# Will this change to a Trainium2 kernel pass its check?

The kernel runs 3 model parts in a row (falcon, hunyuan, whisper) on the 8 cores of one Trainium2 chip. It is written with Tile and Bass and kept as a source tree under src/, which a build step joins into one file. The check builds it, runs it in the instruction-level simulator with the race detector on, and compares the outputs with a reference. The source before the change passes.

## The change

~~~diff
--- a/src/common/arena.py
+++ b/src/common/arena.py
@@ -11,7 +11,6 @@
         return f"{name}_{self.serial}"
     def tile(self, name, shape, dtype, offset):
         assert offset + bytes_of(shape, dtype) <= END, (name, shape, offset)
-        print("TILE", self._name(name), shape, offset, bytes_of(shape, dtype))
         return self.sbuf.tile(list(shape), dtype, name=self._name(name), offset=offset)
     def bank(self, name, shape, dtype, bank):
         return self.psum.tile(list(shape), dtype, name=self._name(name), offset=BANK * bank)
--- a/src/common/layout.py
+++ b/src/common/layout.py
@@ -50,10 +50,12 @@
     mean=(3,), var=(4,), gps=(5, 6, 5), bps=(7,), xps=(6, 7),
     up=(0, 1, 2, 3, 4, 5), dn=(0, 1, 2, 3, 4, 0, 1, 2, 3, 4, 0, 1, 2, 3, 4, 0, 1, 0),
 )
-WHISPER = dict(memT=R1, w_up=R0, w_down=R0 + 12800, w_coO=R0 + 25600, w_coC=R0 + 28160)
-WHISPER_EARLY = EARLY + [(R4 + 9280, R4 + 17856), (R1 + 25344, R3)]
-WHISPER_BESIDE = [(R3, E2), (R1 + 15360, R1 + 16896), (R5, R5 + 11072), (R4 + 17856, R0), (R0 + 31744, R5)]
-WHISPER_BEHIND = [(R1 + 16896, R1 + 25344), (R0 + 29440, R0 + 31744), (R4, R4 + 9280), (R2, R2 + 16896), (R2 + 19712, R1)]
+WHISPER = dict(memT=R1, w_up=R0, w_down=R2, w_coO=R0 + 22528, w_coC=R0 + 25088)
+WHISPER_EARLY = EARLY + [(R4 + 9280, R4 + 17856)]
+WHISPER_BESIDE = [(R3, E2), (R1 + 15360, R1 + 16896), (R5, R5 + 11072), (R4 + 17856, R0), (R0 + 31744, R5),
+                  (R1 + 25344, R3), (R0 + 16896, R0 + 22528)]
+WHISPER_BEHIND = [(R1 + 16896, R1 + 25344), (R0 + 26368, R0 + 31744), (R0 + 12800, R0 + 16896), (R4, R4 + 9280),
+                  (R2 + 12800, R2 + 16896), (R2 + 19712, R1)]
 WHISPER_KEPT = WHISPER_BESIDE + WHISPER_BEHIND
 WHISPER_BANKS = dict(
     lnA=(5,), hT=(7, 5), b_qkv=(2,), xres=(3,), qk=(6,), v=(7,),
@@ -83,7 +85,7 @@
     ffn = _of(HUNYUAN, w_up=16896, part=8448, w_down=16896, gate=5632, hid=9216, t4=6336, xb=2112, u3=4608,
               recv=33792, cAll=16896, rall=3072, x2tok=2112)
     _apart("whisper's first weights beside hunyuan's ffn", ffn + HUNYUAN_KEPT + WHISPER_EARLY)
-    down = _of(HUNYUAN, part=8448, w_down=16896, hid=9216, t4=6336, recv=33792, x2tok=2112)
+    down = _of(HUNYUAN, part=8448, w_down=16896, hid=9216, t4=5632, o=2112, recv=33792, x2tok=2112)
     down += _of(WHISPER, memT=15360)
     _apart("whisper's first stages beside hunyuan's down projection", down + HUNYUAN_KEPT + WHISPER_EARLY + WHISPER_BESIDE)
     late = _of(WHISPER, memT=15360, w_up=12800, w_down=12800, w_coO=2560, w_coC=1280)
--- a/src/hunyuan/ffn.py
+++ b/src/hunyuan/ffn.py
@@ -6,10 +6,9 @@
 from src.hunyuan.config import D, HALF, HT, KT, NT, SL
 def alloc_ffn(k):
     k.hid = k.at("hid", [128, HT, NT, 128], BF)
-    k.part = k.ring("part", [128, D], BF, 3)
     k.u3 = k.ring("u3", [128, 8, HALF], F32, 3)
     k.t4 = k.ring("t4", [128, 4, SL], F32, 2)
-    k.o = k.ring("o", [128, SL], BF, 2)
+    k.o = k.ring("o", [128, SL], BF, NT)
 @scoped
 def prepare_up(k, k0, k1):
     nc = k.nc
@@ -55,14 +54,16 @@
     def chunk(self, tt, c):
         k, nc = self.k, self.k.nc
         if c == 0:
-            self.parts[tt] = k.part.next()
+            at = ("part", 2816 * tt) if tt < 3 else ("recv", 2816 * (tt - 3))
+            self.parts[tt] = k.at(at[0], [128, D], BF, "part", plus=at[1])
         part, cols = self.parts[tt], slice(512 * c, min(512 * c + 512, D))
         d = k.bank("dn", [128, 512], F32)[:, 0:cols.stop - cols.start]
         k.wdn.moving(nc, d, lambda ht: k.hid[:, ht, tt, :], cols)
         def out():
             copy(nc, ACT, part[:, cols], d)
             if cols.stop == D:
-                k.exchange.broadcast(k.recv[tt][:], part[:], rearrange="R p (S n) -> S p R n", sizes={"n": SL})
+                how = dict(rearrange="R p (S n) -> S p R n", sizes={"n": SL})
+                k.exchange.broadcast(k.recv[tt][:], part[:], "down", **how)
         return out
     def tile(self, tt):
         with self.k.nc.named_scope(f"down_tile{tt}"):
@@ -78,10 +79,12 @@
             nc.vector.tensor_tensor(t4[:, 1, :], t4[:, 0, :], k.gsl[:], ALU.mult)
             nc.vector.tensor_tensor(o[:], t4[:, 1, :], k.x2tok[:, tt, :], ALU.add)
             if tt == 0:
-                k.outg[tt].share(k.exchange, o[:])
+                k.outg[tt].share(k.exchange, o[:], "down")
                 k.outg[tt].store(nc.sync, k.out[block(tt), :])
             else:
-                k.outg[tt].to_rank0(k.exchange, o[:], own=True)
+                k.outg[tt].to_rank0(k.exchange, o[:], own=True, group="down")
+    def settle(self):
+        self.k.exchange.settle("down")
     def store(self, *tts):
         k = self.k
         with k.nc.named_scope("down_store"):
--- a/src/schedule.py
+++ b/src/schedule.py
@@ -17,7 +17,7 @@
     hunyuan.to_x2(h)
     hunyuan.ffn_up(h, load_next=lambda: load_whisper(w))
     tiles = [*hunyuan.down_tiles(h), *whisper.receive_tiles(w)]
-    program.exchange.open(Block(tiles, 12 + 20))
+    program.exchange.open(Block(tiles, 13 + 20))
     whisper.take_rows(w, h.outg[0])
     whisper.start(w)
     down = Down(h)
--- a/src/whisper/plan.py
+++ b/src/whisper/plan.py
@@ -113,6 +113,7 @@
     spread_cq(k)
     run("K40")
     swap_k(k, 0, 4)
+    down.settle()
     run("T50 T51 K41")
     cross_q(k)
     run("K50 K51 M4 v_bias", load=False)
~~~

## Review

The change moves the down-projection part tiles to fixed offsets, widens the ring named o, regroups exchange broadcasts under the name down and moves Whisper weight offsets. At which byte offsets do the Hunyuan and Whisper tiles lie, and which regions do R0 to R5, E2 and EARLY name?

~~~text
$ cat -n src/common/layout.py | sed -n '1,80p'
1	KB = 1024
2	END = 207 * KB + 512
3	SHARED = (209920, END)
4	FALCON = dict(
5	    w_up0=0, w_up1=16 * KB,
6	    x_late=0,
7	    h_in=16 * KB,
8	    w_o=32 * KB,
9	    mix_in=48 * KB,
10	    outbuf=32 * KB,
11	    own=76 * KB,
12	    h2=64 * KB,
13	    x2=80 * KB,
14	    mix_src=88 * KB,
15	    x=92 * KB, xn=100 * KB, h=108 * KB, w_qkv=124 * KB, v=148 * KB, ka=153 * KB, qa=161 * KB, pt=169 * KB,
16	    mix=181 * KB, junk=182 * KB,
17	    w_up2=92 * KB, w_up3=108 * KB, w_down1=124 * KB, w_down2=140 * KB, recv=156 * KB, part=168 * KB,
18	    rest=181 * KB,
19	)
20	FALCON_KEPT = [(189 * KB, SHARED[0])]
21	FALCON_BANKS = dict(acc=(0, 1), s0=(2,), s1=(3,), st=(4,), pv=(6, 7))
22	R4 = 0
23	R0 = R4 + 24640
24	R5 = R0 + 32768
25	E1 = R5 + 13824
26	R2 = E1 + 21440
27	R1 = R2 + 34144
28	R3 = R1 + 30976
29	E2 = R3 + 16896
30	E3 = E2 + 23904
31	HUNYUAN = dict(
32	    wmod01=R2, bm01r=R2 + 11264, wqkv=R2 + 16896, bqkvr=R2 + 28512, cond=R2 + 29568, hrows=R2 + 29920,
33	    hT=R2, xh=R3, wmod2=R3 + 11264,
34	    w_o=R1, w_cq=R0, w_co=R2, qT=R4, kT=R4 + 3072, V=R4 + 6144, pt=R4 + 8288, mix=R4 + 22112,
35	    memx=R5, memT=R5 + 4096, wckv=R5 + 8192,
36	    wmod345=R0, p=R4, cpt=R4 + 4096, mix2=R4 + 7168, mix2T=R4 + 9984, q2=R4 + 12096, x2b=R4 + 13632, csq=R4 + 15744,
37	    qc=R5, cT=R5 + 3072, x2rows=R5 + 5184, rall=R5 + 8000, x2tok=R5 + 11072, cAll=R3,
38	    w_up=R1, part=R1 + 16896, w_down=R0, gate=R0 + 16896, hid=R0 + 22528,
39	    t4=R4, o=R4 + 5632, xb=R4 + 7168, u3=R4 + 17856, recv=R2, outg=R2 + 16896,
40	)
41	EARLY = [(E1, R2), (E2, E3)]
42	HUNYUAN_KEPT = [(E3, SHARED[0])]
43	HUNYUAN_BANKS = dict(
44	    condT=(5,), modps=(6, 7, 3), b01ps=(5,), bqkvps=(6,), turnh=(7,), turnv=(6,),
45	    tp=(0, 1, 2), qk=(3, 4), vv=(5, 6), tq=(7,),
46	    se=(0, 1, 2, 3, 4, 5, 0, 1, 2, 0, 1, 5), s=(0, 1), st=(2, 4), row=(7,), pv=(6,),
47	    ttp=(0, 1), kv=(4, 5), tkn=(6,),
48	    xot=(1, 2), mxt=(3,), acc=(0, 1, 2),
49	    cacc=(0, 1), cs=(3, 4, 7, 3, 0, 1, 4, 7), css=(2,), ctp=(5,), cpv=(6,), m2t=(2,), coacc=(0, 1, 7),
50	    mean=(3,), var=(4,), gps=(5, 6, 5), bps=(7,), xps=(6, 7),
51	    up=(0, 1, 2, 3, 4, 5), dn=(0, 1, 2, 3, 4, 0, 1, 2, 3, 4, 0, 1, 2, 3, 4, 0, 1, 0),
52	)
53	WHISPER = dict(memT=R1, w_up=R0, w_down=R0 + 12800, w_coO=R0 + 25600, w_coC=R0 + 28160)
54	WHISPER_EARLY = EARLY + [(R4 + 9280, R4 + 17856), (R1 + 25344, R3)]
55	WHISPER_BESIDE = [(R3, E2), (R1 + 15360, R1 + 16896), (R5, R5 + 11072), (R4 + 17856, R0), (R0 + 31744, R5)]
56	WHISPER_BEHIND = [(R1 + 16896, R1 + 25344), (R0 + 29440, R0 + 31744), (R4, R4 + 9280), (R2, R2 + 16896), (R2 + 19712, R1)]
57	WHISPER_KEPT = WHISPER_BESIDE + WHISPER_BEHIND
58	WHISPER_BANKS = dict(
59	    lnA=(5,), hT=(7, 5), b_qkv=(2,), xres=(3,), qk=(6,), v=(7,),
60	    qkT=(5,), qkcT=(7,), s=(6, 5, 7), sPT=(6,), smix=(5,),
61	    memT=(0, 1), kv=(2, 3, 4), kv_late=(6, 7),
62	    x=(5, 6), gram=(7,),
63	    cqrows=(0,), cqgb=(5,), cq=(7,), cqT=(7,), cqcT=(5,),
64	    cs=(0, 3), PT=(0, 3, 1, 4), norm=(0,), co=(2,), coc=(5,),
65	    upgb=(4,), x2t=(7,), up=(0, 1, 2, 3, 4), dn=(7, 5, 0), ln3=(6,), red=(4,),
66	)
67	def _apart(what, spans):
68	    spans = sorted(spans)
69	    for (_, end), (start, _) in zip(spans, spans[1:]):
70	        assert end <= start, (what, end, start)
71	def _of(places, **sizes):
72	    return [(places[key], places[key] + size) for key, size in sizes.items()]
73	def check():
74	    for kept in (FALCON_KEPT, HUNYUAN_KEPT + EARLY, WHISPER_KEPT + WHISPER_EARLY):
75	        _apart("spans of a layer", kept + [SHARED])
76	    down = _of(FALCON, w_up0=32 * KB, outbuf=32 * KB, h2=12 * KB, own=3 * KB, x2=8 * KB, w_down1=32 * KB,
77	               recv=24 * KB, rest=8 * KB)
78	    first = _of(HUNYUAN, wmod01=11264, bm01r=5632, wqkv=11616, bqkvr=1056, cond=352, hrows=192)
79	    _apart("hunyuan's first weights beside falcon's down phase", down + FALCON_KEPT + first)
80	    x = [(FALCON["outbuf"], FALCON["outbuf"] + 24 * KB)]
~~~

The layout lines showed recv at R2, part at R1 + 16896 and o at R4 + 5632. How do at, ring and keep in the arena place a tile?

~~~text
$ cat -n src/common/arena.py | sed -n '1,62p'
1	from src.common.base import bytes_of
2	from src.common.layout import END
3	BANK = 2048
4	class Arena:
5	    def __init__(self, tc, stack):
6	        self.sbuf = stack.enter_context(tc.sbuf_pool(name="arena", bufs=1))
7	        self.psum = stack.enter_context(tc.psum_pool(name="banks", bufs=1))
8	        self.serial = 0
9	    def _name(self, name):
10	        self.serial += 1
11	        return f"{name}_{self.serial}"
12	    def tile(self, name, shape, dtype, offset):
13	        assert offset + bytes_of(shape, dtype) <= END, (name, shape, offset)
14	        print("TILE", self._name(name), shape, offset, bytes_of(shape, dtype))
15	        return self.sbuf.tile(list(shape), dtype, name=self._name(name), offset=offset)
16	    def bank(self, name, shape, dtype, bank):
17	        return self.psum.tile(list(shape), dtype, name=self._name(name), offset=BANK * bank)
18	class Frame:
19	    def __init__(self, arena, spans):
20	        self.arena, self.spans = arena, [list(span) for span in spans]
21	    def take(self, size):
22	        for span in self.spans:
23	            if span[0] + size <= span[1]:
24	                span[0] += size
25	                return span[0] - size
26	        raise MemoryError(f"{size} bytes, left: {self.spans}")
27	    def tile(self, name, shape, dtype):
28	        return self.arena.tile(name, shape, dtype, self.take(bytes_of(shape, dtype)))
29	class Ring:
30	    def __init__(self, arena, name, shape, dtype, offset=0, n=1, banks=None):
31	        self.arena, self.name, self.shape, self.dtype = arena, name, shape, dtype
32	        self.offset, self.banks, self.turn = offset, banks, 0
33	        self.n = n if banks is None else len(banks)
34	    def next(self):
35	        k, self.turn = self.turn % self.n, self.turn + 1
36	        if self.banks is not None:
37	            return self.arena.bank(self.name, self.shape, self.dtype, self.banks[k])
38	        return self.arena.tile(self.name, self.shape, self.dtype, self.offset + k * bytes_of(self.shape, self.dtype))
39	class Memory:
40	    def __init__(self, arena, places, kept, banks, **frames):
41	        self.arena, self.places, self.banks = arena, places, banks
42	        self.kept = Frame(arena, kept)
43	        self.frames = {name: Frame(arena, spans) for name, spans in frames.items()}
44	        self.taken = dict.fromkeys(banks, 0)
45	    def at(self, key, shape, dtype, name=None, plus=0):
46	        return self.arena.tile(name or key, shape, dtype, self.places[key] + plus)
47	    def keep(self, name, shape, dtype, frame=None):
48	        return self.frame(frame).tile(name, shape, dtype)
49	    def frame(self, name):
50	        return self.kept if name is None else self.frames[name]
51	    def ring(self, key, shape, dtype, n=1, frame=None):
52	        if key in self.banks:
53	            return Ring(self.arena, key, shape, dtype, banks=self.banks[key])
54	        if key in self.places:
55	            return Ring(self.arena, key, shape, dtype, self.places[key], n)
56	        return Ring(self.arena, key, shape, dtype, self.frame(frame).take(n * bytes_of(shape, dtype)), n)
57	    def bank(self, key, shape, dtype, at=None, name=None):
58	        if at is None:
59	            banks = self.banks[key]
60	            at = banks[self.taken[key] % len(banks)]
61	            self.taken[key] += 1
62	        return self.arena.bank(name or key, shape, dtype, at)
~~~

The diff shows Down.settle called between swap_k and run of T50, which lies in the Whisper plan. In which order does src/whisper/plan.py run the Hunyuan chunks and tiles among its own units and loads?

~~~text
$ cat -n src/whisper/plan.py | sed -n '1,80p'
1	from src.common.base import BF, F32, NC
2	from src.common.handover import Rows
3	from src.whisper.background import background, swap_k, swap_v
4	from src.whisper.config import CW, D, HF, NF, NK, T, TC
5	from src.whisper.context import core_registers, keep_warm
6	from src.whisper.cross_attn import (
7	    co_projection, cross_mix, cross_norm, cross_out, cross_q, cross_q_tiles, cross_qc_tile, cross_scores,
8	    cross_softmax, cross_spread, cross_transpose, fold_cq, gather_cmix, spread_cq, swap_cq,
9	)
10	from src.whisper.loads import late_weights, load_rest
11	from src.whisper.mlp import exchange_partials, final_residual, fold_up, gather_output, mlp, reduce_columns
12	from src.whisper.project import o_projection, residual, residual_columns
13	from src.whisper.self_attn import (
14	    gather_mixC, gather_mixO, evacuate_qk, evacuate_v, ln1_normalize, ln1_transpose, project_qkv, self_mix,
15	    self_mix_transpose, self_scores, self_softmax, self_transposes, self_transposes_c, swap_c,
16	)
17	from src.whisper.vectors import constants, feature_columns, late_constants, more_constants, qkv_bias, row_tables
18	def take_rows(k, rows):
19	    k.x = rows.view(D, tokens=slice(0, T))
20	def receive_tiles(k):
21	    k.qkc_in = k.keep("qkc_in", [T, 2, 32], BF)
22	    k.cqc = k.keep("cqc", [T, 64], BF)
23	    k.MO = k.keep("MO", [128, NC, T], BF)
24	    k.MC = k.keep("MC", [128, 2, T], BF)
25	    k.X1 = k.keep("X1", [128, NK, T], BF)
26	    k.kx = k.keep("kx", [128, HF], BF)
27	    k.kco = k.keep("kco", [128, HF], BF)
28	    k.kcr = k.keep("kcr", [128, HF], BF)
29	    k.vr = k.keep("vr", [128, NF, 192], BF)
30	    k.vo = k.keep("vo", [128, NF, 128], BF)
31	    k.CO = k.keep("CO", [128, NC, T], BF)
32	    k.CM = k.keep("CM", [64, NC, TC], BF)
33	    k.X2 = k.keep("X2", [128, NK, T], BF)
34	    k.ST1 = k.keep("ST1", [T, NC, 2])
35	    k.ST2 = k.keep("ST2", [T, NC, 2])
36	    k.Y3 = k.keep("Y3", [128, NK * T], BF)
37	    k.OUT = Rows(k.keep("OUT", [T, NC, CW], BF))
38	    shared = [
39	        k.qkc_in, k.cqc, k.MO, k.MC, k.X1, k.kx, k.kcr, k.vr, k.vo, k.CO, k.CM, k.X2, k.ST1, k.ST2, k.Y3, k.OUT,
40	    ]
41	    k.first += [t[:] for t in shared if t is not k.OUT]
42	    return shared
43	def start(k):
44	    k.nc.scalar.preload_act_table_set("natural_log_exp_and_others")
45	    core_registers(k)
46	    constants(k)
47	def to_x1(k, down):
48	    k.bg = background(k)
49	    k.bg.units.update(down.units)
50	    run, warm = k.bg.run, lambda n, bank=4: keep_warm(k, n, bank)
51	    down.tile(0)
52	    down.tile(1)
53	    k.lnA, out = feature_columns(k, k.rowsA, "lnA", "lnA", F32)
54	    out()
55	    qkv_bias(k)
56	    down.finish(0)
57	    load_rest(k)
58	    down.tile(2)
59	    down.finish(1)
60	    more_constants(k)
61	    down.tile(3)
62	    ln1_normalize(k)
63	    run("D40 D41")
64	    ln1_transpose(k)
65	    run("D42")
66	    out = residual_columns(k)
67	    project_qkv(k, 0)
68	    project_qkv(k, 1)
69	    out()
70	    down.finish(2)
71	    evacuate_qk(k)
72	    swap_c(k)
73	    project_qkv(k, 2)
74	    self_transposes(k)
75	    run("T00 T01")
76	    self_scores(k, 0)
77	    self_scores(k, 1)
78	    evacuate_v(k)
79	    run("k_bias K00a K01a D50")
80	    self_softmax(k, 0)
~~~

What stands from line 80 of src/whisper/plan.py on, before and after the point where settle is inserted?

~~~text
$ cat -n src/whisper/plan.py | sed -n '80,159p'
80	    self_softmax(k, 0)
81	    self_softmax(k, 1)
82	    self_mix_transpose(k, (0, 1))
83	    self_mix(k, (0, 1))
84	    gather_mixO(k)
85	    run("K00b D51")
86	    self_transposes_c(k)
87	    run("T10")
88	    self_scores(k, 2)
89	    run("T11 D52")
90	    self_softmax(k, 2)
91	    run("K01b T20")
92	    self_mix_transpose(k, (2,))
93	    self_mix(k, (2,))
94	    gather_mixC(k)
95	    row_tables(k)
96	    late_constants(k)
97	    run("K10 K11 T21")
98	    down.finish(3)
99	    down.store(1, 2, 3)
100	    run("M0 own K20")
101	    k.res1 = residual(k, k.xb, 4, 0, "res1")
102	    o_projection(k, lambda: run("K21 T30"), lambda: run("T31"))
103	def to_cross_mix(k, down):
104	    bg, run, warm = k.bg, k.bg.run, lambda n, bank: keep_warm(k, n, bank)
105	    run("norms K30")
106	    down.finish(4)
107	    run("T40 K31")
108	    fold_cq(k)
109	    down.finish(5)
110	    down.store(4, 5)
111	    bg.loads += late_weights(k)
112	    run("T41 M2")
113	    spread_cq(k)
114	    run("K40")
115	    swap_k(k, 0, 4)
116	    run("T50 T51 K41")
117	    cross_q(k)
118	    run("K50 K51 M4 v_bias", load=False)
119	    swap_cq(k)
120	    cross_q_tiles(k)
121	    bg.settle()
122	    swap_k(k, 4, 6)
123	    k.kv = "kv_late"
124	    k.res2 = residual(k, k.x1f, 5, 2, "res2", more=6)
125	    run("V00 V01 V10 V11")
126	    bg.settle()
127	    swap_v(k, 0, 2)
128	    cross_scores(k, 0)
129	    cross_qc_tile(k)
130	    cross_softmax(k, 0)
131	    def value(f, load=True):
132	        run("V%d0 V%d1" % (f, f), load=load)
133	        bg.settle()
134	        swap_v(k, f, f + 1)
135	    value(2)
136	    cross_scores(k, 1)
137	    cross_softmax(k, 1)
138	    k.nc.scalar.preload_act_table_set("gelu_apprx_tanh_and_others")
139	    value(3)
140	    value(4, load=False)
141	    cross_norm(k, 0)
142	    value(5, load=False)
143	    cross_transpose(k, 0, 0)
144	    cross_transpose(k, 1, 0)
145	    cross_transpose(k, 0, 1)
146	    cross_transpose(k, 1, 1)
147	    warm(1, 6)
148	    cross_mix(k, [(g, f) for g in range(2) for f in range(4)] + [(0, 4), (1, 4)])
149	    cross_norm(k, 1)
150	    cross_spread(k)
151	    warm(1, 6)
152	    cross_mix(k, [(0, 5), (1, 5)], last=True)
153	    cross_out(k)
154	    gather_cmix(k)
155	def to_output(k):
156	    keep_warm(k, 6, 6)
157	    fold_up(k, (0, 1, 2))
158	    co_projection(k, lambda: keep_warm(k, 2, 3))
159	    fold_up(k, (3, 4))
~~~

The diff moves w_down of Whisper to R2 and w_coO and w_coC inside R0. Which loads fill these weights in src/whisper/loads.py?

~~~text
$ cat -n src/whisper/loads.py | sed -n '1,51p'
1	from src.common.base import BF, NC
2	from src.common.stream import Load
3	from src.common.vectors import rows_load, side_by_side
4	from src.common.weights import Weight, rows_along
5	from src.whisper.config import CW, D, NF, NK, NM, UP
6	def weight(k, name, cols, per=None, n=NK, **how):
7	    return Weight(k, name, rows_along(k.ins[name][:, :], n), n, cols, per, **how)
8	def load_first(k):
9	    ins, early = k.ins, "early"
10	    k.w_qkv = [weight(k, "w_" + n, CW, frame=early) for n in "qkv"]
11	    k.w_ck = weight(k, "w_ck", 320, 5, frame=early)
12	    k.mem = [k.ahead(f"mem{f}", [128, D], BF) for f in range(NF)]
13	    k.w_cv = weight(k, "w_cv", 320, 5, frame=early)
14	    k.w_oO = k.ahead("w_oO", [128, NC, CW], BF)
15	    k.w_oC = k.ahead("w_oC", [128, 2, CW], BF)
16	    k.w_cq = weight(k, "w_cq", CW, frame=early)
17	    memr = ins["mem"][:, :].rearrange("(f p) d -> p f d", p=128)
18	    wo = ins["w_o"][:, :].rearrange("(i r) c -> r i c", r=320)
19	    mid = ins["w_o"][:, :].rearrange("(i r) c -> i r c", r=320)[:, 128:192].rearrange("i (s q) c -> i s (q c)", q=2)
20	    def mem(*fs):
21	        return [Load(k.mem[f], [(k.mem[f][:], memr[:, f])]) for f in fs]
22	    w_o = [Load(k.w_oO, [(k.w_oO[:, 0::2], wo[0:128]), (k.w_oO[:, 1::2], wo[192:320])])]
23	    w_o += [Load(k.w_oC, [(k.w_oC[:].rearrange("p q c -> p (q c)"), mid)])]
24	    w_qkv = [w.load(0) for w in k.w_qkv]
25	    k.rest = [mem(3, 4), w_o + mem(5), k.w_cq.loads() + k.w_cv.loads()]
26	    k.first += [load.tile[:] for load in [*w_qkv, *k.w_ck.loads(), *k.w_cq.loads(), *k.w_cv.loads()]]
27	    k.stream.section("whisper", [vectors(k), w_qkv, mem(0) + k.w_ck.loads(), mem(1, 2)])
28	def load_rest(k):
29	    k.stream.section("whisper_rest", k.rest)
30	def vectors(k):
31	    rows = [
32	        ("rowsA", D, ("g_a", "b_a")), ("rowsB", D, ("g_c", "b_c", "g_m", "b_m")),
33	        ("rowsO", CW, ("b_o", "b_co", "b_down")), ("b_ck", 320, ("b_ck",)), ("b_cv", 320, ("b_cv",)),
34	        ("b_cq", CW, ("b_cq",)), ("b_up", UP, ("b_up",)),
35	    ]
36	    loads = []
37	    for name, width, inputs in rows:
38	        tile = k.ahead(name, [len(inputs), width], BF)
39	        setattr(k, name, tile)
40	        loads.append(rows_load(k, tile, inputs))
41	    k.b_qkv = k.ahead("b_qkv", [1, 3 * CW], BF)
42	    return loads + [side_by_side(k, k.b_qkv, ("b_q", "b_k", "b_v"), CW)]
43	def late_weights(k):
44	    k.w_coO = k.at("w_coO", [128, NC, CW], BF)
45	    k.w_coC = k.at("w_coC", [64, 4, CW], BF)
46	    wco = k.ins["w_co"][:, :].rearrange("(i r) c -> r i c", r=320)
47	    k.w_up = weight(k, "w_up", UP, 1, whole=True)
48	    k.w_down = weight(k, "w_down", D, 1, NM, whole=True)
49	    co = [Load(k.w_coO, [(k.w_coO[:, 0::2], wco[0:128])]), Load(k.w_coO, [(k.w_coO[:, 1::2], wco[192:320])])]
50	    co += [Load(k.w_coC, [(k.w_coC[:], wco[128:192])])]
51	    return co + k.w_up.loads() + k.w_down.loads(split=2)
~~~

The diff places part 3 to 5 at recv plus 2816 per tile, and the plan calls late_weights after finish(5) and before the new settle. The hazard is w_down lying over the unsettled part tiles at R2. Which unit or load runs between late_weights and settle?

~~~text
$ cat -n src/whisper/background.py | sed -n '1,80p'
1	from src.common.base import ALU, BF, F32, block
2	from src.common.evacuate import ACT, DVE, copy, shift
3	from src.common.planner import Background
4	from src.common.tensor import turn
5	from src.whisper.config import HF, NF, NK
6	from src.whisper.vectors import vector_units
7	def background(k):
8	    clash = lambda pending, name: pending[:1] == "T" and name[0] not in "TD" and pending[1] == name[1]
9	    return Background(k.stream, kv_units(k), clash, lambda: k.last)
10	def kv_units(k):
11	    nc = k.nc
12	    k.memT = k.at("memT", [128, NK, HF], BF)
13	    k.kn = k.keep("kn", [128, 2 * HF], BF)
14	    k.vn = k.keep("vn", [128, NF, 320], BF)
15	    k.b_ckf = k.keep("b_ckf", [128, 3])
16	    k.kv = "kv"
17	    def transpose(f, half):
18	        def unit():
19	            pt = k.bank("memT", [128, 5, 128], BF)
20	            k.last = turn(nc, [(pt[:, a, :], k.mem[f][:, 5 * half + a :: NK]) for a in range(5)], k.ident)
21	            dst = k.memT[:, 5 * half : 5 * half + 5, block(f)]
22	            return lambda: copy(nc, (DVE, ACT)[half], dst, pt[:])
23	        return unit
24	    def k_heads(f, n):
25	        cell = {}
26	        dst, bias = k.kn[:, block(NF * n + f)], k.b_ckf[:, n : n + 1]
27	        cols = slice(192 * n, 192 * n + 128)
28	        def multiply(half):
29	            of_mem = lambda a: k.memT[:, a, block(f)]
30	            k.last = k.w_ck.stationary(nc, cell["ps"][:], of_mem, cols, range(5 * half, 5 * half + 5))
31	        def first():
32	            cell["ps"] = k.bank(k.kv, [128, 128], F32)
33	            multiply(0)
34	        def second():
35	            multiply(1)
36	            ps = cell["ps"]
37	            return lambda: shift(nc, (DVE, ACT)[n], dst, ps[:], bias)
38	        def whole():
39	            first()
40	            return second()
41	        return first, second, whole
42	    def k_middle(f):
43	        def unit():
44	            ps = k.bank(k.kv, [128, 128], F32)
45	            for a in range(NK):
46	                for b in range(2):
47	                    nc.tensor.matmul(
48	                        ps[64 * b : 64 * b + 64, :], lhsT=k.w_ck.row(a)[:, 128:192], rhs=k.memT[:, a, block(f + b)],
49	                        start=a == 0, stop=a == NK - 1,
50	                    )
51	            def out():
52	                for b in range(2):
53	                    half = slice(64 * b, 64 * b + 64)
54	                    shift(nc, ACT, k.kco[0:64, block(f + b)], ps[half, :], k.b_ckf[half, 2:3])
55	            return out
56	        return unit
57	    def v_block(f):
58	        cell = {}
59	        def first():
60	            cell["ps"] = ps = k.bank(k.kv, [128, 320], F32)
61	            k.last = k.w_cv.moving(nc, ps[:], lambda a: k.memT[:, a, block(f)], ts=range(0, 5))
62	        def second():
63	            ps = cell["ps"]
64	            k.last = k.w_cv.moving(nc, ps[:], lambda a: k.memT[:, a, block(f)], ts=range(5, NK))
65	            return lambda: nc.vector.tensor_tensor(out=k.vn[:, f, :], in0=ps[:], in1=k.b_cvb[:], op=ALU.add)
66	        return [first, second]
67	    k_bias, norms, own, v_bias = vector_units(k)
68	    units = dict(k_bias=k_bias, norms=norms, own=own, v_bias=v_bias)
69	    for f in range(NF):
70	        v = v_block(f)
71	        for n in range(2):
72	            units[f"T{f}{n}"] = transpose(f, n)
73	            for part, unit in zip(("a", "b", ""), k_heads(f, n)):
74	                units[f"K{f}{n}{part}"] = unit
75	            units[f"V{f}{n}"] = v[n]
76	        if f % 2 == 0:
77	            units[f"M{f}"] = k_middle(f)
78	    return units
79	def swap_k(k, lo, hi):
80	    at = block(lo, hi - lo)
~~~

The background lines take Background from src/common/planner.py. How many loads does Background issue per unit, and can one of w_down leave before the settle?

~~~text
$ cat -n src/common/planner.py | sed -n '60,131p'
60	            if slot is None:
61	                return None
62	            ready = max(ready, slot)
63	        return max(ready, self.clock.get(eng, 0.0))
64	    def _pick(self, avail):
65	        first, able = {}, {}
66	        for o in avail:
67	            found = [(s + cost, s, eng) for eng, (cost, _) in o.ways.items() if (s := self._start(o, eng)) is not None]
68	            if found:
69	                _, start, eng = min(found)
70	                able.setdefault(eng, []).append((start, o))
71	                first[eng] = min(first.get(eng, start), start)
72	        assert able, "planner: every available op waits for a PSUM bank, such as " + avail[0].name
73	        eng = min(first, key=first.get)
74	        start, o = min(
75	            ((start, o) for start, o in able[eng] if start <= first[eng] + 0.02), key=lambda so: (so[1].prio, so[1].seq)
76	        )
77	        return o, eng, start
78	    def run(self):
79	        waits, users, avail, held = {}, {}, [], {}
80	        for o in self.ops:
81	            pending = [d for d in o.deps if d.end is None]
82	            for d in pending:
83	                users.setdefault(d, []).append(o)
84	            if pending:
85	                waits[o] = len(pending)
86	            else:
87	                avail.append(o)
88	        self.ops = []
89	        while avail:
90	            o, eng, start = self._pick(avail)
91	            avail.remove(o)
92	            for tag in o.opens:
93	                turn = self.turn[tag]
94	                held[o, tag], self.slots[tag][turn] = turn, None
95	                self.turn[tag] = (turn + 1) % len(self.slots[tag])
96	            cost, emit = o.ways[eng]
97	            o.engine, o.end = eng, start + cost
98	            self.clock[eng] = o.end
99	            self.log.append((start, o.end, eng, o.name))
100	            o.last = emit()
101	            if o.pace:
102	                wait_for(self.tc, o.last, o.pace.last, "pacing")
103	            for opener, tag in o.closes:
104	                assert (opener, tag) in held, f"planner: {o.name} closes {opener.name}, which holds no bank"
105	                self.slots[tag][held.pop((opener, tag))] = o.end + SEM_US
106	            for u in users.get(o, ()):
107	                waits[u] -= 1
108	                if not waits[u]:
109	                    del waits[u]
110	                    avail.append(u)
111	        assert not waits, "planner: unreachable ops, such as " + next(iter(waits)).name
112	def in_order(words, jobs):
113	    for word in words.split():
114	        jobs[word[0]](*map(int, word[1:]))
115	class Background:
116	    def __init__(self, stream, units, clash, mark):
117	        self.stream, self.units, self.clash, self.mark = stream, units, clash, mark
118	        self.evacuate, self.pending = None, ""
119	        self.loads = []
120	    def run(self, names, load=True):
121	        for name in names.split():
122	            assert not self.clash(self.pending, name), (self.pending, name)
123	            after = self.units.pop(name)()
124	            self.settle()
125	            self.evacuate, self.pending = after, name
126	            if self.loads and load:
127	                self.stream.behind([self.loads.pop(0)], self.mark())
128	    def settle(self):
129	        if self.evacuate:
130	            self.evacuate()
131	        self.evacuate, self.pending = None, ""
~~~

Lines 126 to 127 of src/common/planner.py issue one load per unit: T41, M2 and K40 stand before the settle and the list opens with three w_co loads. How large are Whisper's constants, and how does its context split early and kept frames?

~~~text
$ grep -rnE '^[A-Z, ]+ = |Memory\(|Frame|WHISPER|def ahead|k\.ring\(|k\.next\(|\.first\b' src/whisper
src/whisper/config.py:2:T = 96
src/whisper/config.py:3:D = 1280
src/whisper/config.py:4:NK = 10
src/whisper/config.py:5:CW = 160
src/whisper/config.py:6:HF = 768
src/whisper/config.py:7:NF = 6
src/whisper/config.py:8:UP = 640
src/whisper/config.py:9:NM = 5
src/whisper/config.py:10:EPS = 1e-5
src/whisper/config.py:11:SCALE = 0.125
src/whisper/config.py:12:NA, NB, TC = 60, 36, 48
src/whisper/mlp.py:107:    for ap in k.first:
src/whisper/plan.py:41:    k.first += [t[:] for t in shared if t is not k.OUT]
src/whisper/loads.py:26:    k.first += [load.tile[:] for load in [*w_qkv, *k.w_ck.loads(), *k.w_cq.loads(), *k.w_cv.loads()]]
src/whisper/context.py:4:from src.common.layout import WHISPER, WHISPER_BANKS, WHISPER_EARLY, WHISPER_KEPT
src/whisper/context.py:9:        memory = Memory(program.arena, WHISPER, WHISPER_KEPT, WHISPER_BANKS, early=WHISPER_EARLY)
src/whisper/context.py:12:        self.first = []
src/whisper/context.py:13:    def ahead(self, name, shape, dtype):
src/whisper/context.py:15:        self.first.append(tile[:])
~~~

The config gives T = 96, CW = 160, NK = 10; context.py fills kept tiles from WHISPER_KEPT, first fit. A tile kept ahead of the settle that spills into R1 + 16896 would wait on part. Which tiles does src/whisper/self_attn.py keep, in which order and with which shapes, so that the fill of the first-fit frame at the settle can be added up?

~~~text
$ grep -rnE '^def |keep\(|k\.at\(|ring\(|\.gpsimd' src/whisper/self_attn.py
8:def ln1_normalize(k):
10:    st = RowStats.on(k.keep("ln1_st", [T, 21]), 3)
14:    k.xn = k.keep("xn", [T, D], BF)
17:def ln1_transpose(k):
19:    k.hT = k.keep("hT", [128, NK, T], BF)
25:def project_qkv(k, n):
32:def evacuate_qk(k):
33:    k.qk = k.keep("qk", [T, 2, CW], BF)
35:def evacuate_v(k):
36:    k.v = k.keep("v", [T, CW], BF)
38:def swap_c(k):
43:def self_transposes(k):
46:    k.qkT = k.keep("qkT", [128, 2, T], BF)
49:def self_transposes_c(k):
52:    k.qkcT = k.keep("qkcT", [64, 2, T], BF)
56:def self_scores(k, h):
60:        k.s_mx = k.keep("s_mx", [T, 3])
61:        k.s_nm = k.keep("s_nm", [T, 3])
62:        k.s_sum = k.keep("s_sum", [T, 3])
63:        k.s_rl = k.keep("s_rl", [T, 3])
64:        k.sP = k.keep("sP", [T, 3, T], BF)
77:def self_softmax(k, h):
85:def self_mix_transpose(k, heads):
90:    k.sPT = k.keep("sPT" + tag, [T, n, T], BF)
93:def self_mix(k, heads):
101:        k.mixO = k.keep("mixO", [128, T], BF)
107:        k.mixC = k.keep("mixC", [32, T], BF)
109:def gather_mixO(k):
111:def gather_mixC(k):
~~~

Which tiles does src/whisper/vectors.py keep, in which order and with which shapes, for the same sum over the first-fit frame?

~~~text
$ grep -rnE '^def |    def |keep\(|k\.at\(|ring\(|\.gpsimd' src/whisper/vectors.py
7:def constants(k):
10:    k.mask = k.keep("mask", [T, T], BF)
11:    nc.gpsimd.memset(k.mask[:], 0.0)
13:    k.second = k.keep("second", [1, 2], BF)
17:    k.QA, k.QB, k.QC = (k.keep(n, [128, 120], BF) for n in ("QA", "QB", "QC"))
20:def more_constants(k):
22:    k.identf = k.keep("identf", [128, 128])
24:    k.every16 = k.keep("every16", [128, 16], BF)
29:def late_constants(k):
30:    k.minus_half = k.consts.minus_half(k.nc.gpsimd)
32:        k.nc.gpsimd.memset(t[64:128, :], 0.0)
33:    k.mark["cleared"] = k.nc.gpsimd.memset(k.OUT[:], 0.0)
34:def row_tables(k):
36:    k.sel = k.keep("sel", [120, 2, 128], BF)
37:    k.tok = k.keep("tok", [120, 2, T], BF)
38:    k.tokC = k.keep("tokC", [120, TC], BF)
39:    nc.gpsimd.memset(k.sel[:], 1.0)
40:    nc.gpsimd.memset(k.tok[:], 0.0)
41:    nc.gpsimd.memset(k.tokC[:], 0.0)
42:    def select(ap, op, fill, base, mult, step):
44:        nc.gpsimd.affine_select(
54:def qkv_bias(k):
58:    k.b_qkvb = k.keep("b_qkv_bc", [T, 3, CW], BF)
60:def feature_columns(k, rows, name, key, dtype):
66:    cols = k.keep(name, [128, NK, n], dtype)
68:def own_columns(k, m):
70:def vector_units(k):
72:    def k_bias():
79:    def norms():
82:    def own():
89:        k.own = k.keep("own", [80, 2, 7])
91:    def v_bias():
94:        k.b_cvb = k.keep("b_cv_bc", [128, 320], BF)
~~~

Which tiles does src/whisper/project.py keep for residual and o_projection?

~~~text
$ cat -n src/whisper/project.py | sed -n '9,88p'
9	    pt = k.bank("xres", [80, 2, T], BF)
10	    turn(nc, [(pt[:, m, :], k.x[:, own_columns(k, m)]) for m in range(2)], k.ident)
11	    k.xb = k.keep("xb", [80, 2, T])
12	    return lambda: copy(nc, DVE, k.xb[:], pt[:])
13	def residual(k, res, bias, gain, name, more=None):
14	    nc = k.nc
15	    scaled = k.keep(name + "_g", [80, 2, T])
16	    own = lambda m, i: k.own[:, m, i : i + 1]
17	    for m in range(2):
18	        shift(nc, DVE, res[:, m, :], res[:, m, :], own(m, bias))
19	        scale(nc, DVE, scaled[:, m, :], res[:, m, :], own(m, gain))
20	    final = res
21	    if more is not None:
22	        final = k.keep(name + "_f", [80, 2, T])
23	        for m in range(2):
24	            shift(nc, DVE, final[:, m, :], res[:, m, :], own(m, more))
25	    return res, scaled, k.own[:, :, gain], final
26	def o_projection(k, waiting, meanwhile):
27	    tiles = [(k.w_oO[:, r, :], k.MO[:, r, :]) for r in range(NC)]
28	    tiles += [(k.w_oC[:, q, :], k.MC[:, q, :]) for q in range(2)]
29	    k.x1f = project_columns(k, tiles, NC, k.res1, "x1", k.X1, k.ST1, waiting, meanwhile)
30	def project_columns(k, tiles, split, res, name, X, ST, waiting, meanwhile):
31	    nc = k.nc
32	    full_res, scaled, gain, final_res = res
33	    yps = [k.bank("x", [80, T], F32) for m in range(2)]
34	    half = k.keep(name + "h", [80, 2, T], BF)
35	    order = [(m, n) for m in range(2) for n in range(split)]
36	    order += [(m, n) for m in range(2) for n in range(split, len(tiles))]
37	    for m, n in order:
38	        if (m, n) == (0, split):
39	            waiting()
40	        w, act = tiles[n]
41	        nc.tensor.matmul(yps[m][:], lhsT=w[:, m::2], rhs=act, start=n == 0, stop=n == len(tiles) - 1)
42	    for m in range(2):
43	        nc.vector.scalar_tensor_tensor(
44	            out=half[:, m, :], in0=yps[m][:], scalar=gain[:, m : m + 1], in1=scaled[:, m, :],
45	            op0=ALU.mult, op1=ALU.add,
46	        )
47	    gather_x(k, half, X)
48	    raw = k.keep(name + "r", [80, 2, T], BF)
49	    for m in range(2):
50	        nc.vector.tensor_tensor(out=raw[:, m, :], in0=yps[m][:], in1=full_res[:, m, :], op=ALU.add)
51	    meanwhile()
52	    gr = k.bank("gram", [T, T + 1], F32)
53	    for m in range(2):
54	        row, last = raw[:, m, :], m == 1
55	        accumulate(nc, [(gr[:, 0:T], row, row, m == 0, last), (gr[:, T : T + 1], row, k.ones[0:80, 0:1], False, last)])
56	    st = k.keep(name + "_st", [T, 2])
57	    junk = k.keep(name + "_junk", [T, T])
58	    nc.vector.scalar_tensor_tensor(
59	        out=junk[:], in0=gr[:, 0:T], scalar=1.0 / D, in1=k.identf[:T, :T], op0=ALU.mult, op1=ALU.mult,
60	        accum_out=st[:, 1:2],
61	    )
62	    nc.vector.tensor_scalar(out=st[:, 0:1], in0=gr[:, T : T + 1], scalar1=-1.0 / D, scalar2=None, op0=ALU.mult)
63	    k.exchange.broadcast(ST[:], st[:], "local", repeat="R t c -> S t R c")
64	    k.mark[name + "s"] = k.exchange.cc.last_trigger
65	    full = k.keep(name + "f", [80, 2, T])
66	    for m in range(2):
67	        nc.vector.tensor_tensor(out=full[:, m, :], in0=yps[m][:], in1=final_res[:, m, :], op=ALU.add)
68	    return full
69	def gather_x(k, half, dst):
70	    k.exchange.broadcast(
71	        dst[:].rearrange("p (a m) t -> p a (m t)", m=2), half[:].rearrange("q m t -> q (m t)"), "local",
72	        repeat="R (s a) f -> S (R s) a f", sizes=dict(s=16, a=5),
73	    )
74	def token_sums(k, ST, name):
75	    st = k.keep(name + "_tot", [T, 4])
76	    k.nc.vector.tensor_reduce(out=st[:, 0:2], in_=ST[:].rearrange("t r c -> t c r"), axis=AXX, op=ALU.add)
77	    return st, st[:, 0:1]
78	def token_variance(k, st, eps):
79	    nc = k.nc
80	    nmean, ex2, mean, var = (st[:, n : n + 1] for n in range(4))
81	    nc.vector.tensor_scalar(out=mean, in0=nmean, scalar1=-1.0, scalar2=None, op0=ALU.mult)
82	    nc.vector.scalar_tensor_tensor(out=var, in0=nmean, scalar=mean, in1=ex2, op0=ALU.mult, op1=ALU.add)
83	    nc.vector.tensor_scalar(out=var, in0=var, scalar1=0.0, scalar2=eps, op0=ALU.max, op1=ALU.add)
84	    return var
85	def token_stats(k, ST, name):
86	    nc = k.nc
87	    st, nmean = token_sums(k, ST, name)
88	    var = token_variance(k, st, EPS)
~~~

Which tiles do fold_cq and spread_cq in src/whisper/cross_attn.py keep ahead of the settle, and which tiles does cross_q keep after it?

~~~text
$ cat -n src/whisper/cross_attn.py | sed -n '8,46p'
8	def fold_cq(k):
9	    nc = k.nc
10	    rows = k.bank("cqrows", [2, CW], F32)
11	    k.w_cq.moving(nc, rows[:], lambda a: k.lnB[:, a, 0:2], last=False)
12	    k.last = nc.tensor.matmul(rows[:], lhsT=k.second[:], rhs=k.b_cq[:], start=False, stop=True)
13	    full = k.keep("cqrows", [2, CW])
14	    copy(nc, DVE, full[:], rows[:])
15	    k.cq_rows = k.keep("cqrows_hilo", [2, 2, CW], BF)
16	    hi_lo(nc, k.cq_rows[:, 0, :], k.cq_rows[:, 1, :], full[:])
17	    k.row_of = k.keep("row_of", [2, 2, T], BF)
18	    for n in range(2):
19	        nc.vector.tensor_copy(k.row_of[:, n, :], k.ident[0:2, n : n + 1].broadcast_to([2, T]))
20	def spread_cq(k):
21	    nc = k.nc
22	    ps = k.bank("cqgb", [T, 2, CW], F32)
23	    for n in range(2):
24	        chain(nc, ps[:, n, :], [(k.row_of[:, n, :], k.cq_rows[:, part, :]) for part in range(2)])
25	    k.cq_gb = k.keep("cq_gb", [T, 2, CW])
26	    copy(nc, ACT, k.cq_gb[:], ps[:])
27	def cross_q(k):
28	    nc = k.nc
29	    ps = k.bank("cq", [T, CW], F32)
30	    k.w_cq.moving(nc, ps[:], lambda a: k.X1[:, a, :])
31	    nmean, rstd = token_stats(k, k.ST1, "ln2")
32	    tmp = k.keep("cq_tmp", [T, CW])
33	    nc.vector.scalar_tensor_tensor(
34	        out=tmp[:], in0=k.cq_gb[:, 0, :], scalar=nmean, in1=ps[:], op0=ALU.mult, op1=ALU.add
35	    )
36	    k.cq = k.keep("cq", [T, CW], BF)
37	    nc.vector.scalar_tensor_tensor(
38	        out=k.cq[:], in0=tmp[:], scalar=rstd, in1=k.cq_gb[:, 1, :], op0=ALU.mult, op1=ALU.add
39	    )
40	def swap_cq(k):
41	    def moves(par):
42	        at = (128, 0)[par]
43	        return [(flip, [(k.cqc[:, 32 * par : 32 * par + 32], k.cq[:, at : at + 32])]) for flip in (1, 0)]
44	    k.exchange.pair(moves, "local")
45	def cross_q_tiles(k):
46	    nc = k.nc
~~~

The lines showed fold_cq and spread_cq keep 640, 640, 384 and 1280 bytes per partition, and cross_q keeps cq_tmp and cq after the settle. Does the check accept the changed kernel?

## Verdict

1. Part 3 to 5 move onto recv (R2), 2816 bytes per tile. finish(0) and finish(1) precede down.tile(3) and D40, finish(2) precedes D50 (whisper/plan.py lines 56 to 79).
2. w_down lies over part 3 to 5, and late_weights allocates it before the settle. One load leaves per unit (planner.py lines 126 and 127): T41, M2 and K40 take the three w_co loads, w_up comes next, so w_down is written after the settle.
3. The risk that weighs most: a tile written on part 0 to 2 (R1 + 16896) before the settle would wait for it and could deadlock. First fit over the two added spans leaves cq_gb, the last tile, likely near 3700 of 5632 bytes in R0 + 16896, so nothing likely spills.

Forecast: passes.

## The check

~~~text
tile_stack_falcon_hunyuan_whisper.py: 50 modules, 3425 lines
Relative error of output 0 in the simulator: 4.741e-03
Relative error of output 1 in the simulator: 5.486e-03
Relative error of output 2 in the simulator: 7.070e-03
1 passed
~~~

## What the pass rests on

The kernel passed. The choice that weighs most is likely the settle ahead of the first write on the old part bytes. What does Tile do with a source named in acquire_for_writing when a later send wait comes?

~~~text
$ cat -n lib/concourse/tile.py | sed -n '636,715p'
(library or docs, not printed)
~~~

Where does src call settle on the exchange or on Down?

~~~text
$ grep -rnE 'settle\(' src
src/hunyuan/ffn.py:86:    def settle(self):
src/hunyuan/ffn.py:87:        self.k.exchange.settle("down")
src/whisper/plan.py:116:    down.settle()
src/whisper/plan.py:122:    bg.settle()
src/whisper/plan.py:127:    bg.settle()
src/whisper/plan.py:134:        bg.settle()
src/whisper/plan.py:166:    k.exchange.settle("local")
src/common/exchange.py:41:                self.settle(name)
src/common/exchange.py:112:    def settle(self, name):
src/common/planner.py:51:    def settle(self, name, group, sent, us, prio):
src/common/planner.py:53:        return self.op(name, {"pool": (0.1, lambda: self.exchange.settle(group))}, [a], prio, scope=name)
src/common/planner.py:124:            self.settle()
src/common/planner.py:128:    def settle(self):
src/falcon/plan.py:40:            after.append(k.settle(f"settle_h2_{s - 1}", "h2", k.h2_in[s - 1], 8.0, 8.5))
src/falcon/ln1.py:105:        k.x_read.append(k.settle(f"settle_{tag}", tag, share[tag], 22.0, 8.5))
~~~

By the tile.py lines, Tile does not follow the completion of a send that names local_sem; the kernel itself announces the increment of each such send, in the arm that issued it, by a wait_inc that names the sources in acquire_for_writing. The grep showed line 116 of src/whisper/plan.py as the lone caller of Down.settle. What does the check report when that settle falls back to the close of the block?

Line 116 of src/whisper/plan.py settles the group down before w_down is written over part 3 to 5 and before later Whisper tiles spill onto part 0 to 2. Without it, Exchange.close settles the group after the whole Whisper layer. That wait still names the part tiles as sources, so Tile likely holds the first write of w_down until it, while Pool must first issue Whisper sends that depend on w_down. The kernel should fail at the build with a deadlock of tile slots.

~~~diff
--- a/src/whisper/plan.py
+++ b/src/whisper/plan.py
@@ -113,7 +113,6 @@
     spread_cq(k)
     run("K40")
     swap_k(k, 0, 4)
-    down.settle()
     run("T50 T51 K41")
     cross_q(k)
     run("K50 K51 M4 v_bias", load=False)
~~~

Deadlock at the build: Tile's scheduler likely reports a tile waiting for the release of a part tile, whose last use is the settle at the close of the block.

~~~text
tile_stack_falcon_hunyuan_whisper.py: 50 modules, 3424 lines
E   concourse.bass_interp.DeadlockException: Deadlock detected!
E   Tile res2_g_893_20590 (needed by I-20592, InstTensorScalarPtr from src/common/evacuate.py:16) is waiting for a slot of tag 'offset=143712 bytes=768 bufs=1 align_bytes=32' of pool 'arena' (bufs=1); live tiles on the bytes of that tag's free slots: part_758_17089.
E   Tile kv_late_904_20901 (needed by I-20902, InstMatmult from src/common/tensor.py:3) is waiting for a slot of tag 'offset=12288 bytes=2048 bufs=1 align_bytes=32' of pool 'banks' (bufs=1); all of that tag's slots are held by kv_late_895_20598.
E   If the tiles on a line above must be live at the same time, raise bufs= for their tag or give some of them another tag.
E   If tiles on the same bytes must be live at the same time, give one of them other bytes, for example with offset= or a larger ring window.
Core 0 deadlocked waiting for tile slot res2_g_893_20590 (space=SB, bytes=98304, tag=Some("offset=143712 bytes=768 bufs=1 align_bytes=32_arena_95")) in I-20592
Core 0 deadlocked waiting for tile slot kv_late_904_20901 (space=PSUM, bytes=262144, tag=Some("offset=12288 bytes=2048 bufs=1 align_bytes=32_banks_98")) in I-20902
(cores stuck: [0]; every core's waits and its program are in check.log)
1 failed
~~~

## Why

The changed kernel broadcasts the part tiles in the group "down", and in src/whisper/plan.py down.settle() settles that group ahead of the residual call that makes res2_g. With this settle the check passed. With its line removed, the one caller of Down.settle, the build stopped in Tile's scheduler: res2_g, at offset 143712 (R1 + 16896, where part 0 lies), waited for a slot on whose bytes part_758 was still live. The two runs bear out the settle for these bytes. They do not isolate part 3 to 5 under w_down, the wider o ring or the slot count, since the deadlock text names none of them.

In these runs, a new tile on part's bytes held where part's last use was traced ahead of that tile's first write, and failed where part's settle was left to come after it.

Read before the verdict: src/common/layout.py:1-80, src/common/arena.py:1-62, src/whisper/plan.py:1-80, src/whisper/plan.py:80-159, src/whisper/loads.py:1-51, src/whisper/background.py:1-80, src/common/planner.py:60-131, src/whisper/project.py:9-88, src/whisper/cross_attn.py:8-46.
